# Will this change to a Trainium2 kernel pass its check?

The kernel runs 3 model parts in a row (gptneo, difft, gpt2xl) on the 8 cores of one Trainium2 chip. It is written with Tile and Bass and kept as a source tree under src/, which a build step joins into one file. The check builds it, runs it in the instruction-level simulator with the race detector on, and compares the outputs with a reference. The source before the change passes.

## The change

~~~diff
--- a/src/common/sems.py
+++ b/src/common/sems.py
@@ -6,7 +6,7 @@
     "at_pe", "at_v", "at_x",
     "ex_pe", "ex_v", "ex_a",
     "res", "res_pe", "fin",
-    "cut_pe", "cut_v", "cut_a", "tab_pe", "tab_v",
+    "cut_v", "tab_pe", "tab_v",
     "hc", "rt_v", "ds_pe", "ds_v", "ds_x", "ds_w", "dw_pe", "dw_v", "dm_a", "sg_a",
     "in_v", "in_a", "q_v", "xa_pe", "xa_v", "xa_a", "f_v", "f_a", "f_r",
     "tx0", "tx1", "txh0", "txh1", "txy", "txx",
--- a/src/difft/plan.py
+++ b/src/difft/plan.py
@@ -48,7 +48,8 @@
         *(Load("d_w" + n, getattr(m, "d_w" + n)[:], matrix(k, n), gate) for n in "qkv"), Load("d_wo", m.d_wo[:], matrix(k, "o", E), gate),
     ]
 def gate_loads(k, gate):
-    return [Load("d_gate", k.m.d_gate[:], matrix(k, "mgate"), gate), Load("d_up", k.m.d_up[:], matrix(k, "mup"), gate)]
-def down_load(k, gate):
-    return [Load("d_dn", k.m.d_dn[:], matrix(k, "mdown"), gate)]
+    return [Load("d_gate", k.m.d_gate[:], matrix(k, "mgate"), gate)]
+def ffn_loads(k, gate):
+    gate = [*gate, (k.s.ag_i1, 16)]
+    return [Load("d_up", k.m.d_up[:], matrix(k, "mup"), gate), Load("d_dn", k.m.d_dn[:], matrix(k, "mdown"), gate)]
 
--- a/src/difft/prep.py
+++ b/src/difft/prep.py
@@ -1,22 +1,23 @@
-from src.common.ctx import ACT, ALU, BF16
+from src.common.ctx import ACT, ALU, BF16, G
 from src.common.stream import landed
 from src.difft.config import CUT, E, MIX_GAIN, T
 from src.loads import J
 def cut(k, at, n):
-    m, s, dve = k.m, k.s, k.dve
+    m, s, dve, b = k.m, k.s, k.dve, n % G
     lam = m.lamc[:].rearrange("p (i j) -> p i j", j=2)
     dve.tensor_tensor(out=m.lamp[:], in0=lam[:, :, 0], in1=lam[:, :, 1], op=ALU.mult).then_inc(s.cut_v, 1)
     k.pe.wait_ge(s.cut_v, 1)
-    k.pe.matmul(k.bank[7][:, :2], m.ones[:E, :], m.lamp[:], start=True, stop=True).then_inc(s.cut_pe, 1)
-    k.act.wait_ge(s.cut_pe, 1)
-    k.act.activation(out=m.lame[:], in_=k.bank[7][:, :2], func=ACT.Exp).then_inc(s.cut_a, 1)
-    dve.wait_ge(s.cut_a, 1)
+    k.pe.wait_ge(s.gfree[b], n // G)
+    k.pe.matmul(k.bank[b][:, :2], m.ones[:E, :], m.lamp[:], start=True, stop=True).then_inc(s.gfull[b], 1)
+    k.act.wait_ge(s.gfull[b], n // G + 1)
+    k.act.activation(out=m.lame[:], in_=k.bank[b][:, :2], func=ACT.Exp).then_inc(s.gfree[b], 1)
+    dve.wait_ge(s.gfree[b], n // G + 1)
     dve.memset(m.cutv[:], 1.0).then_inc(s.cut_v, 1)
     dve.wait_ge(s.cut_v, 2)
     dve.scalar_tensor_tensor(
         out=m.cutv[:, 1:2], in0=m.lame[:, 1:2], scalar=-CUT, in1=m.lame[:, 0:1], op0=ALU.add, op1=ALU.subtract
     ).then_inc(s.cut_v, 1)
-    k.pe.wait_ge(s.cut_a, 1)
+    return n + 1
 def tables(k, at, n):
     m, s, pe, dve = k.m, k.s, k.pe, k.dve
     for name in ("cos0", "cos1", "sin0", "sin1"):
--- a/src/gpt2xl/plan.py
+++ b/src/gpt2xl/plan.py
@@ -11,12 +11,12 @@
             t[r, 2 * (A * r + i) + 1, i] = 1
         t[r, :, A] = r == 7
     return t.reshape(8 * 128, 8)
-def matrices(k, keys, qkv, out, up, down):
+def matrices(k, keys, qkv, out):
     arena.row(k, keys, ("x_k", [128, B * 2, 128], BF16))
     arena.row(k, qkv, ("x_wq", [P, C, COLS], BF16), ("x_wk", [P, C, COLS], BF16), ("x_wv", [P, C, COLS], BF16))
     arena.row(k, qkv, ("x_v", [128, B * 2, 128], BF16))
-    arena.row(k, up, ("x_up", [P, C, HID], BF16))
-    arena.row(k, down, ("x_dn", [128, M, D], BF16))
+    arena.row(k, keys, ("x_up", [P, C, HID], BF16))
+    arena.row(k, qkv, ("x_dn", [128, M, D], BF16))
     return arena.row(k, out, ("x_wo", [128, HP, D], BF16), ("yrow", [80, 2048], BF16))
 def work(k, at):
     at = arena.row(k, at, ("xo", [16, 1536], BF16))
@@ -57,9 +57,10 @@
     return cache(k, "k", k.m.x_k[:], gate)
 def value_load(k, gate):
     return cache(k, "v", k.m.x_v[:], gate)
-def up_load(k, gate):
-    return tall("x_up", k.m.x_up[:], rows(k, "up"), gate)
-def down_loads(k, gate):
+def up_load(k):
+    return tall("x_up", k.m.x_up[:], rows(k, "up"), [(k.s.xa_pe, 1)])
+def down_loads(k):
+    gate = [(k.s.xa_pe, 4)]
     down = k.ins["gpt2xl_w_down"]
     return [
         Load("x_dn", k.m.x_dn[:, : M - 1, :], down[: HID - LAST, :].rearrange("(c p) n -> p c n", p=128), gate),
--- a/src/gptneo/exchange.py
+++ b/src/gptneo/exchange.py
@@ -13,9 +13,10 @@
     m, s = k.m, k.s
     e, q = E[f"o{g}"], Q[f"o{g}"]
     x = m.res[:, :, tokens(g)]
+    if e == 0:
+        k.pe.wait_ge(s.res, 2)
+        k.dve.wait_ge(s.res, 2)
     ps = own.fold(k, e, (getattr(s, f"a2a_o{g}"), exchange.SENDERS), [m.recv[:, t, :] for t in GROUPS[g]], m.sel16, 128, C, A)
-    if e == 0:
-        k.dve.wait_ge(s.res, 2)
     own.add(k, e, x, ps, x)
     own.sums(k, e, q, x, 128, C, mean=True)
 def attn_norm(k, at, n, g, load):
--- a/src/layout.py
+++ b/src/layout.py
@@ -45,7 +45,7 @@
     qkv = dplan.attention(k, front)
     first = qkv + 24576
     ends = [dplan.first(k, first) - up, dplan.gates(k, up) - down, dplan.work(k, down) - end]
-    ends.append(xplan.matrices(k, front, qkv, first, up, gather) - up)
+    ends.append(xplan.matrices(k, front, qkv, first) - up)
     ends.append(xplan.work(k, down + 12800) - end)
     print("layout", end, k.nc.sbuf_usable_end - k.base - end, ends)
     assert max(ends) <= 0
--- a/src/order.py
+++ b/src/order.py
@@ -1,4 +1,4 @@
-ROWS = ("o0", "o1", "o2", "d0", "d1", "p0", "d2", "e0", "p1", "p2", "x0", "e1", "e2", "x1")
+ROWS = ("o0", "o1", "o2", "d0", "d1", "p0", "d2", "e0", "p1", "p2", "e1", "x0", "e2", "x1")
 E = {name: i for i, name in enumerate(ROWS)}
 Q = {name: i for i, name in enumerate(r for r in ROWS if r[0] != "e" and r != "x1")}
 
--- a/src/schedule.py
+++ b/src/schedule.py
@@ -54,23 +54,25 @@
         if t == 2:
             for i in range(1, 7):
                 steps.insert(2 * i, (consts.vectors, i))
-            steps += [(consts.settle,), (dprep.cut,)]
+            steps.append((consts.settle,))
         if t == 3:
             steps.insert(3, (own_in.load, 0))
             steps.insert(8, (own_in.load, 1))
         steps = [s for s in steps if len(s) == 1 or s[0] is consts.vectors or 0 <= s[1] < neo.T]
+        if t == 3:
+            steps.insert(10, (exchange.attn_fold, 0))
         if t == 4:
-            steps.insert(0, (exchange.attn_fold, 0))
-            steps.insert(5, (exchange.attn_norm, 0, False))
+            steps = [
+                (qkv.queries, 4), (exchange.attn_norm, 0, False), (qkv.keys, 4), (attn.scores, 3), (qkv.values, 4), (attn.weights, 3), (attn.mix, 3), (oproj.tile, 3)
+            ]
         n = go(k, at, n, *steps)
     return n
 def feed(k, at, n):
     up, down = (lambda g, j: (ffn.up, g, j)), (lambda g, u: (ffn.down, g, u))
     n = go(
-        k, at, n, (attn.scores, 4), (attn.weights, 4), (attn.mix, 4), up(0, 0), (oproj.tile, 4), (load, dplan.attention_loads, ("o", 4)),
-        (load, xplan.qkv_loads, ("o", 4)), up(0, 1), up(0, 2), (exchange.attn_fold, 1), up(0, 3),
-        (exchange.attn_norm, 1, True), down(0, 0), down(0, 1), (exchange.attn_fold, 2), down(0, 2), down(0, 3), (exchange.attn_norm, 2, True),
-        *(down(0, u) for u in range(4, 8)),
+        k, at, n, (attn.scores, 4), (dprep.cut,), up(0, 0), (attn.weights, 4), up(0, 1), (attn.mix, 4), up(0, 2), (oproj.tile, 4),
+        (load, dplan.attention_loads, ("o", 4)), (load, xplan.qkv_loads, ("o", 4)), (exchange.attn_fold, 1), up(0, 3), (exchange.attn_norm, 1, True),
+        down(0, 0), down(0, 1), down(0, 2), (exchange.attn_fold, 2), down(0, 3), down(0, 4), (exchange.attn_norm, 2, True), *(down(0, u) for u in range(5, 8)),
     )
     n = go(
         k, at, n, *(up(1, j) for j in range(4)), (dex.enter_fold, 0), down(1, 0), (dex.enter_norm, 0, True), *(down(1, u) for u in range(1, 4)),
@@ -81,7 +83,7 @@
         k, at, n, (dqkv.heads, 0, q), (dqkv.heads, 0, kk), (dqkv.turn, 0, q), (dqkv.values, 0), (dqkv.turn, 0, kk), up(2, 0), (own.fetch,),
         (dattn.scores, 0), (dattn.weights, 0), up(2, 1), (dattn.turn, 0), up(2, 2), (own.fetch,), (dattn.mix, 0), up(2, 3),
         (load, dplan.gate_loads, ("up", 2)), (dattn.out, 0), down(2, 0), (doproj.tile, 0), (dex.enter_fold, 1), down(2, 1),
-        (dex.enter_norm, 1, True), down(2, 2), down(2, 3), (load, dplan.down_load, ("dn", 2)), (load, xplan.out_load, ("do", 0)),
+        (dex.enter_norm, 1, True), down(2, 2), down(2, 3), (load, dplan.ffn_loads, ("dn", 2)), (load, xplan.out_load, ("do", 0)),
     )
 def difft(k, at, n):
     q, kk = 0, 1
@@ -96,16 +98,13 @@
         k, at, n, (dqkv.heads, 2, q), (dqkv.heads, 2, kk), (dqkv.turn, 2, q), (dqkv.values, 2), (dqkv.turn, 2, kk), (dex.fold_out, 0), (xenter.send,),
         (dattn.scores, 3), (rows.publish, 0, k.m.y0T[:], E["d2"], k.y0s[:, :, :]), (dattn.weights, 3), (dattn.turn, 3), (dattn.mix, 3),
         (dex.attn_fold, 1), (dattn.out, 3), (doproj.tile, 3), (load, xplan.key_load, ("do", 3)), (dex.attn_norm, 1, False), (xenter.norm, False),
-        (xenter.pick,), (xqkv.project,), (load, xplan.value_load, ("xq",)), (dex.attn_fold, 2), (dex.attn_norm, 2, False),
-        *((xkeys.turn, u) for u in range(12)),
+        (xenter.pick,), (xqkv.project,), (load, xplan.value_load, ("xq",)), (dex.attn_fold, 2), (dex.attn_norm, 2, False), *(up(1, c) for c in range(4)),
     )
-    n = go(
-        k, at, n, up(1, 0), (xattn.scores,), up(1, 1), (xattn.softmax,), up(1, 2), up(1, 3), (xattn.mix,), down(1, 0), (xblocks.oproj,),
-        (rows.arrived, 0), down(1, 1), down(1, 2), (xex.attn_out,), *(down(1, u) for u in range(3, 6)), *(up(2, c) for c in range(4)),
-    )
-    end = [(k.s.gfree[at["gu", 2, 3] % G], at["gu", 2, 3] // G + 1)]
+    keys = lambda first: [(xkeys.turn, u) for u in range(first, first + 4)]
     return go(
-        k, at, n, (load, lambda k: xplan.up_load(k, end)), (dex.fold_out, 1), down(2, 0), down(2, 1), down(2, 2), (load, xplan.down_loads, ("gd", 2)),
+        k, at, n, *keys(0), down(1, 0), down(1, 1), *keys(4), down(1, 2), down(1, 3), *keys(8), down(1, 4), (xattn.scores,), (load, xplan.up_load),
+        down(1, 5), (xattn.softmax,), up(2, 0), up(2, 1), (own.fetch,), (xattn.mix,), (load, xplan.down_loads), up(2, 2), (xblocks.oproj,), up(2, 3),
+        (rows.arrived, 0), (dex.fold_out, 1), down(2, 0), (xex.attn_out,), down(2, 1), down(2, 2),
     )
 def gpt2xl(k, at, n):
     go(
~~~

## Review

The diff moves exchange.attn_fold for group 0 to step 10 of the t == 3 list and reorders feed and difft steps. Starting from the src/schedule.py hunk: in which order do own_in.load, attn_fold and the later steps stand before the change?

~~~text
$ cat -n src/schedule.py | sed -n '36,115p'
36	    return n
37	def load(k, at, n, make, *slots):
38	    stream.issue(k, J, make(k, *([(k.s.gfull[at[j] % G], at[j] // G + 1)] for j in slots)))
39	def front(k, at):
40	    first, rest = plan.loads(k, consts.loads(k))
41	    stream.issue(k, J, first)
42	    k.pid = k.sp.partition_id()
43	    stream.issue(k, J, rest(dplan.small(k) + xplan.small(k)))
44	    k.act.preload_act_table_set(own.TABLE)
45	    consts.fill(k)
46	    n = go(k, at, 0, (norm_in.stats, 0))
47	    consts.build(k)
48	    n = go(k, at, n, (norm_in.scale, 0), (norm_in.turn, 0, 0), (norm_in.turn, 0, 1))
49	    for t in range(neo.T):
50	        steps = [
51	            (norm_in.stats, t + 1), (qkv.queries, t), (attn.scores, t - 1), (norm_in.scale, t + 1), (qkv.keys, t), (norm_in.turn, t + 1, 0),
52	            (attn.weights, t - 1), (qkv.values, t), (attn.mix, t - 1), (norm_in.turn, t + 1, 1), (oproj.tile, t - 1),
53	        ]
54	        if t == 2:
55	            for i in range(1, 7):
56	                steps.insert(2 * i, (consts.vectors, i))
57	            steps += [(consts.settle,), (dprep.cut,)]
58	        if t == 3:
59	            steps.insert(3, (own_in.load, 0))
60	            steps.insert(8, (own_in.load, 1))
61	        steps = [s for s in steps if len(s) == 1 or s[0] is consts.vectors or 0 <= s[1] < neo.T]
62	        if t == 4:
63	            steps.insert(0, (exchange.attn_fold, 0))
64	            steps.insert(5, (exchange.attn_norm, 0, False))
65	        n = go(k, at, n, *steps)
66	    return n
67	def feed(k, at, n):
68	    up, down = (lambda g, j: (ffn.up, g, j)), (lambda g, u: (ffn.down, g, u))
69	    n = go(
70	        k, at, n, (attn.scores, 4), (attn.weights, 4), (attn.mix, 4), up(0, 0), (oproj.tile, 4), (load, dplan.attention_loads, ("o", 4)),
71	        (load, xplan.qkv_loads, ("o", 4)), up(0, 1), up(0, 2), (exchange.attn_fold, 1), up(0, 3),
72	        (exchange.attn_norm, 1, True), down(0, 0), down(0, 1), (exchange.attn_fold, 2), down(0, 2), down(0, 3), (exchange.attn_norm, 2, True),
73	        *(down(0, u) for u in range(4, 8)),
74	    )
75	    n = go(
76	        k, at, n, *(up(1, j) for j in range(4)), (dex.enter_fold, 0), down(1, 0), (dex.enter_norm, 0, True), *(down(1, u) for u in range(1, 4)),
77	        (dprep.tables,), *(down(1, u) for u in range(4, 8)),
78	    )
79	    q, kk = 0, 1
80	    return go(
81	        k, at, n, (dqkv.heads, 0, q), (dqkv.heads, 0, kk), (dqkv.turn, 0, q), (dqkv.values, 0), (dqkv.turn, 0, kk), up(2, 0), (own.fetch,),
82	        (dattn.scores, 0), (dattn.weights, 0), up(2, 1), (dattn.turn, 0), up(2, 2), (own.fetch,), (dattn.mix, 0), up(2, 3),
83	        (load, dplan.gate_loads, ("up", 2)), (dattn.out, 0), down(2, 0), (doproj.tile, 0), (dex.enter_fold, 1), down(2, 1),
84	        (dex.enter_norm, 1, True), down(2, 2), down(2, 3), (load, dplan.down_load, ("dn", 2)), (load, xplan.out_load, ("do", 0)),
85	    )
86	def difft(k, at, n):
87	    q, kk = 0, 1
88	    up, down = (lambda g, c: (dffn.up, g, c)), (lambda g, u: (dffn.down, g, u))
89	    n = go(
90	        k, at, n, (dex.attn_fold, 0), (dex.attn_norm, 0, True), (dqkv.heads, 1, q), (dqkv.heads, 1, kk), (dqkv.turn, 1, q), (dex.enter_fold, 2),
91	        (dqkv.values, 1), (dqkv.turn, 1, kk), (dex.enter_norm, 2, False), (dattn.scores, 1), up(0, 0), (dattn.weights, 1), (dattn.turn, 1),
92	        (own.fetch,), (dattn.scores, 2), up(0, 1), (own.fetch,), (dattn.mix, 1), (dattn.weights, 2), up(0, 2), (dattn.out, 1), (doproj.tile, 1),
93	        (dattn.turn, 2), up(0, 3), (own.fetch,), (dattn.mix, 2), down(0, 0), down(0, 1), down(0, 2), (dattn.out, 2), (doproj.tile, 2),
94	    )
95	    n = go(
96	        k, at, n, (dqkv.heads, 2, q), (dqkv.heads, 2, kk), (dqkv.turn, 2, q), (dqkv.values, 2), (dqkv.turn, 2, kk), (dex.fold_out, 0), (xenter.send,),
97	        (dattn.scores, 3), (rows.publish, 0, k.m.y0T[:], E["d2"], k.y0s[:, :, :]), (dattn.weights, 3), (dattn.turn, 3), (dattn.mix, 3),
98	        (dex.attn_fold, 1), (dattn.out, 3), (doproj.tile, 3), (load, xplan.key_load, ("do", 3)), (dex.attn_norm, 1, False), (xenter.norm, False),
99	        (xenter.pick,), (xqkv.project,), (load, xplan.value_load, ("xq",)), (dex.attn_fold, 2), (dex.attn_norm, 2, False),
100	        *((xkeys.turn, u) for u in range(12)),
101	    )
102	    n = go(
103	        k, at, n, up(1, 0), (xattn.scores,), up(1, 1), (xattn.softmax,), up(1, 2), up(1, 3), (xattn.mix,), down(1, 0), (xblocks.oproj,),
104	        (rows.arrived, 0), down(1, 1), down(1, 2), (xex.attn_out,), *(down(1, u) for u in range(3, 6)), *(up(2, c) for c in range(4)),
105	    )
106	    end = [(k.s.gfree[at["gu", 2, 3] % G], at["gu", 2, 3] // G + 1)]
107	    return go(
108	        k, at, n, (load, lambda k: xplan.up_load(k, end)), (dex.fold_out, 1), down(2, 0), down(2, 1), down(2, 2), (load, xplan.down_loads, ("gd", 2)),
109	    )
110	def gpt2xl(k, at, n):
111	    go(
112	        k, at, n, (xblocks.up,), (dex.fold_out, 2), (rows.publish, 1, k.m.y1T[:], E["e2"], k.y1s[:, :, :]), (xblocks.down,), (rows.arrived, 1),
113	        (xex.fold_out,), (rows.publish, 2, k.m.y2T[:], E["x1"], k.y2s[:, :, :]), (rows.arrived, 2),
114	    )
~~~

Lines 51-64 show attn_fold 0 at t == 4 index 0; the change puts it at index 10 of the t == 3 list, before (attn.mix, 2) and (oproj.tile, 2). From the src/gptneo/exchange.py hunk: which buffers and semaphores does attn_fold use?

~~~text
$ cat -n src/gptneo/exchange.py | sed -n '1,60p'
1	from src.common import exchange, own, rows
2	from src.common.ctx import ALU
3	from src.gptneo.config import A, B_DOWN, B_M, C, D, G_M, GROUPS
4	from src.order import E, Q
5	def tokens(g):
6	    return slice(GROUPS[g][0] * A, (GROUPS[g][-1] + 1) * A)
7	def send(k, g, x, n, rx):
8	    rows.complete(k.pool, k, n)
9	    src, read = exchange.buffer(k, x)
10	    t0, nt = GROUPS[g][0], len(GROUPS[g])
11	    exchange.scatter_rows(k, src[:, :nt, :], k.m.recv[:, t0 : t0 + nt, :], rx, read, A)
12	def attn_fold(k, at, n, g):
13	    m, s = k.m, k.s
14	    e, q = E[f"o{g}"], Q[f"o{g}"]
15	    x = m.res[:, :, tokens(g)]
16	    ps = own.fold(k, e, (getattr(s, f"a2a_o{g}"), exchange.SENDERS), [m.recv[:, t, :] for t in GROUPS[g]], m.sel16, 128, C, A)
17	    if e == 0:
18	        k.dve.wait_ge(s.res, 2)
19	    own.add(k, e, x, ps, x)
20	    own.sums(k, e, q, x, 128, C, mean=True)
21	def attn_norm(k, at, n, g, load):
22	    m, s = k.m, k.s
23	    e, q = E[f"o{g}"], Q[f"o{g}"]
24	    x = m.res[:, :, tokens(g)]
25	    w = x.shape[2]
26	    own.rstd(k, e, q, w, 128, D, True, load)
27	    h, sent = own.buffer(k, q)
28	    own.apply(k, e, q, h[:, : C * w].rearrange("p (c t) -> p c t", c=C), x, 128, C, m.vc1[:, G_M : G_M + C], m.vc1[:, B_M : B_M + C], mean=True)
29	    bias = m.vc1[:, B_DOWN : B_DOWN + C].unsqueeze(2).to_broadcast([128, C, w])
30	    k.dve.tensor_tensor(out=x, in0=x, in1=bias, op=ALU.add).then_inc(s.res, 1)
31	    k.pool.wait_ge(s.ex_v, own.DVE * (e + 1))
32	    exchange.gather(k, h[:, : C * w], hT(k, g).rearrange("p r c t -> p r (c t)"), getattr(s, f"ag_h{g}"), sent)
33	def hT(k, g):
34	    return (k.m.hT0, k.m.hT1, k.m.hT2)[g][:]
~~~

The schedule lines leave open what own_in.load and own.fold share. From names in src/schedule.py and the diff: where are s.res and res_pe set or waited on in src/?

~~~text
$ grep -rnE '\bs\.res\b|res_pe|cut_pe|cut_a|ag_i1|xa_pe|def fold|GROUPS|\bSENDERS|down_load|up_load|cut_v|at_x|"ag_' src
src/gptneo/own_in.py:11:        pe.wait_ge(s.res, 1)
src/gptneo/own_in.py:16:    last.then_inc(s.res_pe, 1)
src/gptneo/own_in.py:17:    dve.wait_ge(s.res_pe, half + 1)
src/gptneo/own_in.py:19:    dve.tensor_tensor(out=m.res[:, half * 8 : half * 8 + 8, :], in0=ps, in1=bias, op=ALU.add).then_inc(s.res, 1)
src/gptneo/config.py:7:GROUPS = ((0, 1), (2, 3), (4,))
src/gptneo/attn.py:13:    pe.wait_ge(s.at_x, 2 * t)
src/gptneo/attn.py:24:    dve.wait_ge(s.at_x, 2 * t)
src/gptneo/attn.py:30:        ).then_inc(s.at_x, 1)
src/gptneo/attn.py:34:    dve.wait_ge(s.at_x, 2 * t + 2)
src/gptneo/ffn.py:4:from src.gptneo.config import A, B_UP, C, GROUPS, M
src/gptneo/ffn.py:12:    nt = len(GROUPS[g])
src/gptneo/ffn.py:16:        pe.wait_ge(getattr(s, f"ag_h{g}"), 16)
src/gptneo/ffn.py:57:    if u == 4 * len(GROUPS[g]) - 1:
src/gptneo/exchange.py:3:from src.gptneo.config import A, B_DOWN, B_M, C, D, G_M, GROUPS
src/gptneo/exchange.py:6:    return slice(GROUPS[g][0] * A, (GROUPS[g][-1] + 1) * A)
src/gptneo/exchange.py:10:    t0, nt = GROUPS[g][0], len(GROUPS[g])
src/gptneo/exchange.py:16:    ps = own.fold(k, e, (getattr(s, f"a2a_o{g}"), exchange.SENDERS), [m.recv[:, t, :] for t in GROUPS[g]], m.sel16, 128, C, A)
src/gptneo/exchange.py:18:        k.dve.wait_ge(s.res, 2)
src/gptneo/exchange.py:30:    k.dve.tensor_tensor(out=x, in0=x, in1=bias, op=ALU.add).then_inc(s.res, 1)
src/gptneo/exchange.py:32:    exchange.gather(k, h[:, : C * w], hT(k, g).rearrange("p r c t -> p r (c t)"), getattr(s, f"ag_h{g}"), sent)
src/gptneo/out.py:2:from src.gptneo.config import A, C, GROUPS
src/gptneo/out.py:5:def fold(k, g):
src/gptneo/out.py:9:    ps = own.fold(k, e, (getattr(s, f"a2a_d{g}"), exchange.SENDERS), [m.recv[:, t, :] for t in GROUPS[g]], m.sel16, 128, C, A)
src/gptneo/out.py:10:    k.dve.wait_ge(s.res, 3 + g)
src/gptneo/oproj.py:4:from src.gptneo.config import GROUP_OF, GROUPS, H
src/gptneo/oproj.py:11:    part = exchange.buffer(k, E[f"o{g}"])[0][:, t - GROUPS[g][0], :]
src/gptneo/oproj.py:25:    if t == GROUPS[g][-1]:
src/schedule.py:84:        (dex.enter_norm, 1, True), down(2, 2), down(2, 3), (load, dplan.down_load, ("dn", 2)), (load, xplan.out_load, ("do", 0)),
src/schedule.py:108:        k, at, n, (load, lambda k: xplan.up_load(k, end)), (dex.fold_out, 1), down(2, 0), down(2, 1), down(2, 2), (load, xplan.down_loads, ("gd", 2)),
src/common/rows.py:45:    k.pool.wait_ge(getattr(k.s, f"rx_y{i}"), exchange.SENDERS)
src/common/own.py:11:def fold(k, e, rx, parts, sel, p, chunks, a, alone=False):
src/common/exchange.py:1:SENDERS, READ = 16, 16
src/common/sems.py:6:    "at_pe", "at_v", "at_x",
src/common/sems.py:8:    "res", "res_pe", "fin",
src/common/sems.py:9:    "cut_pe", "cut_v", "cut_a", "tab_pe", "tab_v",
src/common/sems.py:11:    "in_v", "in_a", "q_v", "xa_pe", "xa_v", "xa_a", "f_v", "f_a", "f_r",
src/common/sems.py:16:    "a2a_o0", "a2a_o1", "a2a_o2", "ag_h0", "ag_h1", "ag_h2", "a2a_d0", "a2a_d1", "a2a_d2",
src/common/sems.py:17:    "ag_i0", "ag_i1", "ag_i2", "a2a_p0", "a2a_p1", "a2a_p2", "ag_f0", "ag_f1", "ag_f2", "a2a_e0", "a2a_e1", "a2a_e2",
src/common/sems.py:18:    "ag_x", "a2a_x0", "ag_g", "a2a_x1",
src/difft/config.py:7:GROUPS = ((0,), (1, 2), (3,))
(88 lines in all)
~~~

attn_fold 0 needs s.res at 2 (exchange.py line 18); src/gptneo/own_in.py lines 11-19 raise it, and group 0 is tiles 0 and 1 (config.py line 7). Following that grep: which PSUM memory and which engine waits does own_in.load use?

~~~text
$ cat -n src/gptneo/own_in.py | sed -n '1,24p'
1	from src.common.ctx import ALU, BF16
2	from src.common.stream import landed
3	from src.gptneo.config import A, B_O, C, T
4	from src.loads import J
5	def load(k, at, n, half):
6	    m, s, pe, dve = k.m, k.s, k.pe, k.dve
7	    if half == 0:
8	        for t in range(T):
9	            landed(pe, k, J[f"own{t}"])
10	    else:
11	        pe.wait_ge(s.res, 1)
12	    ps = k.bank[7][:].bitcast(BF16)[:, : 8 * T * A].rearrange("p (c t) -> p c t", c=8)
13	    for j in range(8):
14	        c = half * 8 + j
15	        last = pe.transpose(ps[:, j, :], m.xrow[: T * A, c * 128 : c * 128 + 128], m.identb[: T * A, : T * A])
16	    last.then_inc(s.res_pe, 1)
17	    dve.wait_ge(s.res_pe, half + 1)
18	    bias = m.vc1[:, B_O + half * 8 : B_O + half * 8 + 8].unsqueeze(2).to_broadcast([128, 8, T * A])
19	    dve.tensor_tensor(out=m.res[:, half * 8 : half * 8 + 8, :], in0=ps, in1=bias, op=ALU.add).then_inc(s.res, 1)
~~~

Whether own.fold shares PSUM with own_in.load was not shown by the lines before. From the own.fold call at exchange.py line 16 and its definition at src/common/own.py line 11: which PSUM columns, slots and waits does fold use on each engine?

~~~text
$ cat -n src/common/own.py | sed -n '1,80p'
1	from src.common.ctx import ACT, ALU, AX
2	PE, DVE, NORM = 2, 10, 3
3	TABLE = "natural_log_exp_and_others"
4	def fetch(k, at, n):
5	    k.act.preload_act_table_set(TABLE)
6	def buffer(k, q):
7	    h, sent = ((k.m.hown0, k.s.txh0), (k.m.hown1, k.s.txh1))[q % 2]
8	    if q >= 2:
9	        k.dve.wait_ge(sent, 16 * (q // 2))
10	    return h, sent
11	def fold(k, e, rx, parts, sel, p, chunks, a, alone=False):
12	    pe, s = k.pe, k.s
13	    pe.wait_ge(*rx)
14	    if e:
15	        pe.wait_ge(s.ex_v, DVE * e - 3)
16	    n = len(parts)
17	    out = k.bank[7][:p, : chunks * n * a].rearrange("p (c t) -> p c t", c=chunks)
18	    for t, rows in enumerate(parts):
19	        for c in range(chunks):
20	            last = pe.matmul(out[:, c, t * a : t * a + a], rows[:, c * p : c * p + p], sel, start=True, stop=True)
21	    last.then_inc(s.ex_pe, PE if alone else 1)
22	    return out
23	def add(k, e, out, psum, res, alone=False):
24	    k.dve.wait_ge(k.s.ex_pe, PE * e + 1)
25	    k.dve.tensor_tensor(out=out, in0=res, in1=psum, op=ALU.add).then_inc(k.s.ex_v, DVE if alone else 1)
26	def sums(k, e, q, x, p, chunks, mean):
27	    s, act, dve, m = k.s, k.act, k.dve, k.m
28	    n = x.shape[2]
29	    sq = m.ex_sq[:p, : chunks * n].rearrange("p (c t) -> p c t", c=chunks)
30	    act.wait_ge(s.ex_v, DVE * e + 1)
31	    act.activation(out=sq, in_=x, func=ACT.Square).then_inc(s.ex_a, 1)
32	    dve.wait_ge(s.ex_v, DVE * e + 1)
33	    if mean:
34	        dve.tensor_reduce(out=m.ex_st[:p, :n], in_=x.rearrange("p c t -> p t c"), axis=AX.X, op=ALU.add)
35	    dve.wait_ge(s.ex_a, NORM * q + 1)
36	    dve.tensor_reduce(out=m.ex_st[:p, n : 2 * n], in_=sq.rearrange("p c t -> p t c"), axis=AX.X, op=ALU.add).then_inc(s.ex_v, 1)
37	def rstd(k, e, q, n, p, width, mean, load):
38	    s, act, dve, pe, m = k.s, k.act, k.dve, k.pe, k.m
39	    pe.wait_ge(s.ex_v, DVE * e + 2)
40	    lo = 0 if mean else n
41	    pe.matmul(k.bank[7][:p, lo : 2 * n], m.ones[:p, :p], m.ex_st[:p, lo : 2 * n], start=True, stop=True).then_inc(s.ex_pe, 1)
42	    if load:
43	        act.preload_act_table_set(TABLE)
44	    if mean:
45	        dve.wait_ge(s.ex_pe, PE * e + 2)
46	        dve.tensor_scalar(out=m.ex_mm[:p, : 2 * n], in0=k.bank[7][:p, : 2 * n], scalar1=1.0 / width, scalar2=None, op0=ALU.mult).then_inc(s.ex_v, 1)
47	        dve.wait_ge(s.ex_v, DVE * e + 3)
48	        dve.tensor_tensor(out=m.ex_var[:p, :n], in0=m.ex_mm[:p, :n], in1=m.ex_mm[:p, :n], op=ALU.mult).then_inc(s.ex_v, 1)
49	        dve.wait_ge(s.ex_v, DVE * e + 4)
50	        dve.tensor_tensor(out=m.ex_var[:p, :n], in0=m.ex_mm[:p, n : 2 * n], in1=m.ex_var[:p, :n], op=ALU.subtract).then_inc(s.ex_v, 1)
51	        act.wait_ge(s.ex_v, DVE * e + 5)
52	        src, scale = m.ex_var[:p, :n], 1.0
53	    else:
54	        act.wait_ge(s.ex_pe, PE * e + 2)
55	        src, scale = k.bank[7][:p, n : 2 * n], 1.0 / width
56	    act.activation(out=m.ex_ln[:p, :n], in_=src, func=ACT.Ln, scale=scale, bias=m.eps[:p, 0:1]).then_inc(s.ex_a, 1)
57	    act.wait_ge(s.ex_a, NORM * q + 2)
58	    act.activation(out=m.ex_rs[:p, :n], in_=m.ex_ln[:p, :n], func=ACT.Exp, scale=-0.5).then_inc(s.ex_a, 1)
59	def apply(k, e, q, h, x, p, chunks, gain, bias=None, mean=False):
60	    s, dve, m = k.s, k.dve, k.m
61	    n = x.shape[2]
62	    shape = [p, chunks, n]
63	    over_c = lambda ap: ap.unsqueeze(1).to_broadcast(shape)
64	    over_t = lambda ap: ap.unsqueeze(2).to_broadcast(shape)
65	    ta = m.ex_ta[:p, : chunks * n].rearrange("p (c t) -> p c t", c=chunks)
66	    tb = m.ex_sq[:p, : chunks * n].rearrange("p (c t) -> p c t", c=chunks)
67	    if mean:
68	        dve.tensor_tensor(out=ta, in0=x, in1=over_c(m.ex_mm[:p, :n]), op=ALU.subtract).then_inc(s.ex_v, 1)
69	        dve.wait_ge(s.ex_v, DVE * e + 6)
70	        dve.wait_ge(s.ex_a, NORM * q + 3)
71	        dve.tensor_tensor(out=tb, in0=ta, in1=over_c(m.ex_rs[:p, :n]), op=ALU.mult).then_inc(s.ex_v, 1)
72	        dve.wait_ge(s.ex_v, DVE * e + 7)
73	        dve.tensor_tensor(out=ta, in0=tb, in1=over_t(gain), op=ALU.mult).then_inc(s.ex_v, 1)
74	        dve.wait_ge(s.ex_v, DVE * e + 8)
75	        dve.tensor_tensor(out=h, in0=ta, in1=over_t(bias), op=ALU.add).then_inc(s.ex_v, 2)
76	    else:
77	        dve.wait_ge(s.ex_a, NORM * q + 3)
78	        dve.tensor_tensor(out=ta, in0=x, in1=over_c(m.ex_rs[:p, :n]), op=ALU.mult).then_inc(s.ex_v, 5)
79	        dve.wait_ge(s.ex_v, DVE * e + 7)
80	        dve.tensor_tensor(out=h, in0=ta, in1=over_t(gain), op=ALU.mult).then_inc(s.ex_v, 3)
~~~

own.py line 17 and own_in.py line 12 both place PSUM in bank 7; the added PE wait s.res 2 precedes the fold matmuls. The t == 4 hunk also puts (qkv.keys, 4) ahead of (attn.scores, 3). From the attn.py grep lines: which key, query and value buffers does attn read?

~~~text
$ cat -n src/gptneo/attn.py | sed -n '1,70p'
1	from src.common.ctx import ACT, ALU, AX, BF16, G
2	from src.gptneo.config import E, H, SCALE
3	def span(t):
4	    first = max(0, t - 2)
5	    return first, t - first + 1
6	def scores(k, at, n, t):
7	    nq = at["qk", t]
8	    m, s, pe, act, dve = k.m, k.s, k.pe, k.act, k.dve
9	    q = (m.q0, m.q1)[t % 2]
10	    first, nk = span(t)
11	    w = nk * 128
12	    pe.wait_ge(s.gfree[nq % G], nq // G + 1)
13	    pe.wait_ge(s.at_x, 2 * t)
14	    for hh in range(H):
15	        out = k.bank[4 + hh]
16	        pe.matmul(out[:, :w], q[:, hh, :], m.kT[:, hh, first * 128 : first * 128 + w], start=True, stop=False)
17	        if nk == 3:
18	            pe.matmul(out[:, :128], m.identb[:], m.maskf[:], start=False, stop=False)
19	        pe.matmul(out[:, w - 128 : w], m.identb[:], m.maskd[:], start=False, stop=True).then_inc(s.at_pe, 1)
20	    for hh in range(H):
21	        dve.wait_ge(s.at_pe, 3 * t + 1 + hh)
22	        dve.reduce_max(out=m.mx[:, hh : hh + 1], in_=k.bank[4 + hh][:, :w], axis=AX.X).then_inc(s.at_v, 1)
23	    dve.wait_ge(s.at_v, 7 * t + 2)
24	    dve.wait_ge(s.at_x, 2 * t)
25	    dve.tensor_scalar(out=m.nm[:], in0=m.mx[:], scalar1=-SCALE, scalar2=None, op0=ALU.mult).then_inc(s.at_v, 1)
26	    act.wait_ge(s.at_v, 7 * t + 3)
27	    for hh in range(H):
28	        act.activation(
29	            out=m.p[:, hh, :w], in_=k.bank[4 + hh][:, :w], func=ACT.Exp, scale=SCALE, bias=m.nm[:, hh : hh + 1], accum_out=m.rs[:, hh : hh + 1]
30	        ).then_inc(s.at_x, 1)
31	def weights(k, at, n, t):
32	    m, s, pe, dve = k.m, k.s, k.pe, k.dve
33	    nk = span(t)[1]
34	    dve.wait_ge(s.at_x, 2 * t + 2)
35	    dve.reciprocal(out=m.ri[:], in_=m.rs[:]).then_inc(s.at_v, 1)
36	    dve.wait_ge(s.at_v, 7 * t + 4)
37	    for hh in range(H):
38	        p = m.p[:, hh, : nk * 128]
39	        dve.tensor_scalar(out=p, in0=p, scalar1=m.ri[:, hh : hh + 1], scalar2=None, op0=ALU.mult).then_inc(s.at_v, 1)
40	    pe.wait_ge(s.at_v, 7 * t + 6)
41	    pT = k.bank[6][:].bitcast(BF16)
42	    for hh in range(H):
43	        for j in range(nk):
44	            col = (hh * 3 + j) * 128
45	            last = pe.transpose(pT[:, col : col + 128], m.p[:, hh, j * 128 : j * 128 + 128], m.identb[:])
46	    last.then_inc(s.at_pe, 1)
47	    dve.wait_ge(s.at_pe, 3 * t + 3)
48	    if t:
49	        mix_1 = at["mix", t - 1]
50	        dve.wait_ge(s.gfull[mix_1 % G], mix_1 // G + 1)
51	    dve.tensor_copy(
52	        out=m.pT[:, :, :nk, :], in_=pT[:, : H * 384].rearrange("p (h j q) -> p h j q", h=H, j=3)[:, :, :nk, :]
53	    ).then_inc(s.at_v, 1)
54	def mix(k, at, n, t):
55	    at["mix", t] = n
56	    nv = at["v", t]
57	    m, s, pe, act = k.m, k.s, k.pe, k.act
58	    out = (m.mix0, m.mix1)[t % 2]
59	    first, nk = span(t)
60	    b = n % G
61	    pe.wait_ge(s.at_v, 7 * t + 7)
62	    pe.wait_ge(s.gfree[nv % G], nv // G + 1)
63	    pe.wait_ge(s.gfree[b], n // G)
64	    for hh in range(H):
65	        for j in range(nk):
66	            last = pe.matmul(
67	                k.bank[b][:, hh * 128 : hh * 128 + 128], m.v[:, first + j, hh * E : hh * E + E], m.pT[:, hh, j, :], start=j == 0, stop=j == nk - 1
68	            )
69	    last.then_inc(s.gfull[b], 1)
70	    act.wait_ge(s.gfull[b], n // G + 1)
~~~

attn.py lines 9-16 show q0/q1 alternating and m.kT read from a column range, with scores in banks 4 and 5; line 41 puts pT in bank 6. The diff takes cut out of bank 7 before own_in.load. From k.bank in those lines: who else uses banks 4 to 7 near there?

~~~text
$ grep -rnE 'bank\[([4-7]|[0-9a-z]+ [+])|k\.bank =|^G =|G = [0-9]|xa_pe|down = k.ins|HID =|^B =|^C =|^M =|^D, |^D =' src
src/gptneo/own_in.py:12:    ps = k.bank[7][:].bitcast(BF16)[:, : 8 * T * A].rearrange("p (c t) -> p c t", c=8)
src/gptneo/config.py:4:M = 8
src/gptneo/attn.py:15:        out = k.bank[4 + hh]
src/gptneo/attn.py:22:        dve.reduce_max(out=m.mx[:, hh : hh + 1], in_=k.bank[4 + hh][:, :w], axis=AX.X).then_inc(s.at_v, 1)
src/gptneo/attn.py:29:            out=m.p[:, hh, :w], in_=k.bank[4 + hh][:, :w], func=ACT.Exp, scale=SCALE, bias=m.nm[:, hh : hh + 1], accum_out=m.rs[:, hh : hh + 1]
src/gptneo/attn.py:41:    pT = k.bank[6][:].bitcast(BF16)
src/common/ctx.py:9:G = 4
src/common/arena.py:15:    k.bank = [k.nc.alloc_psum_tensor(f"bank{b}", [128, 512], F32) for b in range(8)]
src/common/stream.py:1:RING = 12
src/common/consts.py:67:    ps = k.bank[7][:].bitcast(BF16)[:width, :n]
src/common/own.py:17:    out = k.bank[7][:p, : chunks * n * a].rearrange("p (c t) -> p c t", c=chunks)
src/common/own.py:41:    pe.matmul(k.bank[7][:p, lo : 2 * n], m.ones[:p, :p], m.ex_st[:p, lo : 2 * n], start=True, stop=True).then_inc(s.ex_pe, 1)
src/common/own.py:46:        dve.tensor_scalar(out=m.ex_mm[:p, : 2 * n], in0=k.bank[7][:p, : 2 * n], scalar1=1.0 / width, scalar2=None, op0=ALU.mult).then_inc(s.ex_v, 1)
src/common/own.py:55:        src, scale = k.bank[7][:p, n : 2 * n], 1.0 / width
src/common/sems.py:11:    "in_v", "in_a", "q_v", "xa_pe", "xa_v", "xa_a", "f_v", "f_a", "f_r",
src/difft/config.py:4:M = 4
src/difft/attn.py:15:        out = k.bank[4 + hh]
src/difft/attn.py:20:        dve.reduce_max(out=st("mx")[:, hh : hh + 1], in_=k.bank[4 + hh][:, :w], axis=AX.X).then_inc(s.ds_v, 1)
src/difft/attn.py:28:            out=p[:, hh, :w], in_=k.bank[4 + hh][:, :w], func=ACT.Exp, scale=SCALE, bias=st("nm")[:, hh : hh + 1], accum_out=st("rs")[:, hh : hh + 1]
src/difft/attn.py:45:    pT = k.bank[6][:].bitcast(BF16)
src/difft/prep.py:10:    k.pe.matmul(k.bank[7][:, :2], m.ones[:E, :], m.lamp[:], start=True, stop=True).then_inc(s.cut_pe, 1)
src/difft/prep.py:12:    k.act.activation(out=m.lame[:], in_=k.bank[7][:, :2], func=ACT.Exp).then_inc(s.cut_a, 1)
src/difft/prep.py:24:    ps = k.bank[6][:].bitcast(BF16)
src/gpt2xl/attn.py:17:            last = pe.matmul(k.bank[4 + sp][:, b * 8 : b * 8 + 8], m.x_k[:, b * 2 + sp, :], m.qd[:, b, :, :], start=True, stop=True)
src/gpt2xl/attn.py:18:    last.then_inc(s.xa_pe, 1)
src/gpt2xl/attn.py:20:        eng.wait_ge(s.xa_pe, 1)
src/gpt2xl/attn.py:24:            src = k.bank[4 + sp][q, : B * 8].rearrange("p (b h u) -> p h u b", h=H, u=2)[:, h]
src/gpt2xl/attn.py:31:        pe.transpose(k.bank[6][:B, u * S : u * S + S], m.x_s[:, u, :], m.ident[:])
src/gpt2xl/attn.py:33:        last = pe.matmul(k.bank[4][:B, hp * 2 : hp * 2 + 2], m.kd[:, hp, :], m.hsel[:], start=True, stop=True)
src/gpt2xl/attn.py:34:    last.then_inc(s.xa_pe, 1)
src/gpt2xl/attn.py:37:    past = k.bank[6][:B, :].rearrange("b (u h t) -> b h u t", u=4, h=H)
src/gpt2xl/attn.py:38:    me = k.bank[4][:B, :H]
src/gpt2xl/attn.py:39:    dve.wait_ge(s.xa_pe, 2)
src/gpt2xl/attn.py:67:    pT = k.bank[5][:].bitcast(BF16)
src/gpt2xl/attn.py:74:    last.then_inc(s.xa_pe, 1)
src/gpt2xl/attn.py:76:        eng.wait_ge(s.xa_pe, 3)
src/gpt2xl/attn.py:92:            last = pe.matmul(k.bank[4][:, b * 8 : b * 8 + 8], m.x_v[:, b * 2 + sp, :], rhs, start=sp == 0, stop=sp == 1)
src/gpt2xl/attn.py:93:    last.then_inc(s.xa_pe, 1)
src/gpt2xl/attn.py:96:        eng.wait_ge(s.xa_pe, 4)
src/gpt2xl/attn.py:97:        copy(out=m.x_x[q, :, :], in_=k.bank[4][q, : B * 8].rearrange("p (b u h) -> p u h b", u=2, h=H)[:, half]).then_inc(sem, 1)
(45 lines in all)
~~~

That grep shows src/common/consts.py line 67 in bank 7 and xa_pe raised at gpt2xl/attn.py lines 18, 34, 74, 93, after the x_k and x_v matmuls. own_in.load 0 waits for nothing on bank 7; with cut's waits gone, what holds it behind the reader of consts' bank 7 data?

~~~text
$ cat -n src/common/consts.py | sed -n '50,110p'
50	    calls = (
51	        None, (m.vrow1, [J[v] for v in ("b_o", "g_m", "b_m", "b_down", "b_up")], m.vc1[:, 32:]), (m.vrow2, [J["d_g_a"], J["d_g_m"]], m.vc2[:]),
52	        (m.lamr, [J["lam"]], m.lamc[:]), (m.vrow3, x("g_a", "b_a", "b_o", "g_m", "b_m", "b_down"), m.vc3[:]),
53	        (m.vrow4, x("b_q", "b_k", "b_v", "b_up"), m.vc4[:]), (m.vrow5, x("b_last"), m.vc5[:]),
54	    )
55	    columns(k, i, calls[i][0][:], *calls[i][1:])
56	def settle(k, at, n):
57	    landed(k.dve, k, J["x_core"])
58	    k.dve.tensor_copy(out=k.m.selown[:], in_=k.m.x_core[:, : k.m.selown.shape[1]]).then_inc(k.s.cst_v, 1)
59	    for eng in (k.pe, k.act, k.pool, k.dve):
60	        eng.wait_ge(k.s.cst_v, 10)
61	def columns(k, i, rows, loaded, out):
62	    n, width = rows.shape
63	    for j in loaded:
64	        landed(k.pe, k, j)
65	    if i:
66	        k.pe.wait_ge(k.s.cst_v, 2 + i)
67	    ps = k.bank[7][:].bitcast(BF16)[:width, :n]
68	    k.pe.transpose(ps, rows, k.m.identb[:n, :n]).then_inc(k.s.cst_pe, 1)
69	    k.dve.wait_ge(k.s.cst_pe, i + 1)
70	    k.dve.tensor_copy(out=out, in_=ps).then_inc(k.s.cst_v, 1)
~~~

consts.py lines 58-60 and 65-70 make PE wait cst_v 10 in settle, past each column copy out of bank 7; that holds own_in.load. From the gpt2xl/plan.py and layout.py hunks: how large are x_up and x_dn, and how does go take returned n?

~~~text
$ grep -rnE 'front\b.*=|= .*\(k, front|arena\.row\(k.*"(x_(up|dn|wo|wq|k|v)|d_(wq|wo|gate|up|dn))"|"d_w|^([A-Z]+, )*[A-Z]+ = [0-9]|def go|n = .* or n|is None|def row|nc\.alloc_sb|up, down|gather =|"(mup|mgate|mdown)"' src
src/gptneo/config.py:2:T, D, C = 5, 2048, 16
src/gptneo/config.py:3:H, E = 2, 128
src/gptneo/config.py:4:M = 8
src/gptneo/config.py:5:A = 16
src/gptneo/config.py:6:SCALE = 0.0884
src/gptneo/plan.py:18:def ffn(k, up, down):
src/schedule.py:32:def go(k, at, n, *steps):
src/schedule.py:35:        n = n if after is None else after
src/schedule.py:68:    up, down = (lambda g, j: (ffn.up, g, j)), (lambda g, u: (ffn.down, g, u))
src/schedule.py:88:    up, down = (lambda g, c: (dffn.up, g, c)), (lambda g, u: (dffn.down, g, u))
src/common/ctx.py:8:CORES = 8
src/common/ctx.py:9:G = 4
src/common/ctx.py:10:EPS = 1e-05
src/common/arena.py:6:    t = k.nc.alloc_sbuf_tensor_at(name, list(shape), dtype, offset=k.base + offset)
src/common/arena.py:10:def row(k, offset, *specs):
src/common/stream.py:1:RING = 12
src/common/own.py:2:PE, DVE, NORM = 2, 10, 3
src/common/exchange.py:1:SENDERS, READ = 16, 16
src/difft/config.py:2:T, D, C = 4, 1536, 12
src/difft/config.py:3:H, E, V = 2, 96, 192
src/difft/config.py:4:M = 4
src/difft/config.py:5:A = 16
src/difft/config.py:6:SCALE = 0.102062073
src/difft/config.py:11:    **{f"difft_w_{n}": (None, ALL) for n in ("q", "k", "v", "mgate", "mup")},
src/difft/plan.py:8:        ("d_wq", [128, C, H * E], BF16), ("d_wk", [128, C, H * E], BF16), ("d_wv", [128, C, V], BF16), ("d_wo", [E, H, D], BF16),
src/difft/plan.py:48:        *(Load("d_w" + n, getattr(m, "d_w" + n)[:], matrix(k, n), gate) for n in "qkv"), Load("d_wo", m.d_wo[:], matrix(k, "o", E), gate),
src/difft/plan.py:51:    return [Load("d_gate", k.m.d_gate[:], matrix(k, "mgate"), gate), Load("d_up", k.m.d_up[:], matrix(k, "mup"), gate)]
src/difft/plan.py:53:    return [Load("d_dn", k.m.d_dn[:], matrix(k, "mdown"), gate)]
src/difft/qkv.py:17:        landed(pe, k, J[("d_wq", "d_wk")[part]])
src/difft/qkv.py:48:        landed(pe, k, J["d_wv"])
src/difft/oproj.py:17:        landed(pe, k, J["d_wo"])
src/layout.py:33:    gather = arena.row(k, recv, ("recv", [128, 5, 2048], BF16))
src/layout.py:36:    front = arena.row(
src/layout.py:43:    up = nplan.front(k, front)
src/layout.py:45:    qkv = dplan.attention(k, front)
src/loads.py:6:    "cos0", "cos1", "sin0", "sin1", "g_h", "d_wq", "d_wk", "d_wv", "d_wo", "x_wq", "x_wq_4", "x_wk", "x_wk_4", "x_wv", "x_wv_4",
src/gpt2xl/config.py:2:B, D, P, C = 48, 1600, 100, 16
src/gpt2xl/config.py:3:H, E, HP = 4, 64, 2
src/gpt2xl/config.py:5:S = 128
src/gpt2xl/config.py:6:HID, M = 800, 7
(51 lines in all)
~~~

The grep gives x_up 16 x 800 x 2 = 25600 bytes and x_dn 7 x 1600 x 2 = 22400 below qkv + 24576; go keeps n when a step returns None. Following the difft/plan.py lines and layout.py line 45: how far is qkv from front?

~~~text
$ cat -n src/difft/plan.py | sed -n '1,54p'
1	from src.common import arena
2	from src.common.ctx import BF16, F32
3	from src.common.stream import Load
4	from src.difft.config import C, D, E, H, M, T, V
5	def attention(k, at):
6	    return arena.row(
7	        k, at,
8	        ("d_wq", [128, C, H * E], BF16), ("d_wk", [128, C, H * E], BF16), ("d_wv", [128, C, V], BF16), ("d_wo", [E, H, D], BF16),
9	        ("cs", [E, 2, T * 128], BF16), ("d_k", [E, H, T * 128], BF16), ("d_v", [128, T, V], BF16),
10	        ("ghb", [128, V], F32), ("csr", [128, 2, T, 2, 48], BF16), ("ghr", [128, V], BF16),
11	    )
12	def first(k, at):
13	    return arena.row(
14	        k, at,
15	        ("hc_0", [128, C, 1, 128], BF16), ("d_q_0", [E, H, 128], BF16), ("qb_0", [E, 2, H, 128], BF16), ("rt1_0", [E, 256], F32), ("rt2_0", [E, 256], F32),
16	        ("d_p_0", [128, H, 128], BF16), ("d_pT_0", [128, 1, 128], BF16), ("d_sq_0", [128, V], BF16), ("d_mix_0", [128, V], BF16), ("d_mixT_0", [E, H, 128], BF16),
17	        ("d_st_0", [128, 16], F32),
18	    )
19	def gates(k, at):
20	    return arena.row(
21	        k, at,
22	        ("d_gate", [128, C, M * 128], BF16), ("d_up", [128, C, M * 128], BF16), ("sg0", [128, 256], F32), ("sg1", [128, 256], F32),
23	        ("y1T", [128, C, T * 16], BF16), ("rt1_1", [E, 512], F32), ("rt2_1", [E, 512], F32),
24	    )
25	def work(k, at):
26	    return arena.row(
27	        k, at,
28	        ("d_dn", [128, M, D], BF16), ("hc_1", [128, C, 2, 128], BF16), ("d_q_1", [E, H, T * 128], BF16), ("qb_1", [E, 2, H, 256], BF16),
29	        ("d_p_1", [128, H, 512], BF16), ("d_p_2", [128, H, 512], BF16), ("d_pT_1", [128, T, 128], BF16), ("d_sq_1", [128, V], BF16),
30	        ("d_mix_1", [128, V], BF16), ("d_mix_2", [128, V], BF16), ("d_mixT_1", [E, H, 128], BF16), ("d_mixT_2", [E, H, 128], BF16),
31	        ("d_st_1", [128, 16], F32), ("d_st_2", [128, 16], F32),
32	    )
33	def single(k, name, i):
34	    return getattr(k.m, f"{name}_{min(i, 1)}")
35	def double(k, name, i):
36	    return getattr(k.m, f"{name}_{2 - i % 2 if i else 0}")
37	def small(k):
38	    i, m = k.ins, k.m
39	    row = lambda name, at: Load("d_" + name, m.vrow2[at : at + C, :], i["difft_" + name].rearrange("(c p) -> c p", p=128))
40	    return [row("g_a", 0), row("g_m", C), Load("lam", m.lamr[:], i["difft_lam"][:, :])]
41	def matrix(k, name, p=128):
42	    return k.ins["difft_w_" + name].rearrange("(c p) n -> p c n", p=p)
43	def attention_loads(k, gate):
44	    i, m = k.ins, k.m
45	    turn = lambda name, j, half: Load(f"{name}{half}", m.csr[:, j, :, half, :], i["difft_" + name].rearrange("(t p) f -> p t f", p=128), gate)
46	    return [
47	        turn("cos", 0, 0), turn("cos", 0, 1), turn("sin", 1, 0), turn("sin", 1, 1), Load("g_h", m.ghr[:], i["difft_g_h"][:].partition_broadcast(128), gate),
48	        *(Load("d_w" + n, getattr(m, "d_w" + n)[:], matrix(k, n), gate) for n in "qkv"), Load("d_wo", m.d_wo[:], matrix(k, "o", E), gate),
49	    ]
50	def gate_loads(k, gate):
51	    return [Load("d_gate", k.m.d_gate[:], matrix(k, "mgate"), gate), Load("d_up", k.m.d_up[:], matrix(k, "mup"), gate)]
52	def down_load(k, gate):
53	    return [Load("d_dn", k.m.d_dn[:], matrix(k, "mdown"), gate)]
~~~

Plan lines 8-10 sum to 4608 x 3 + 6144 + 2048 x 2 + 1536 + 768 + 1536 + 384 = 28288, so x_up ends below qkv. The moved folds, attn_norm 0 and cut write ex_sq, res, hown and lamp at other places in the order than before. From the layout.py lines: which tiles share bytes with those?

~~~text
$ cat -n src/layout.py | sed -n '1,54p'
1	from src.common import arena, consts, sems
2	from src.common.ctx import BF16, F32
3	from src.difft import config as dif
4	from src.difft import plan as dplan
5	from src.gpt2xl import config as xl
6	from src.gpt2xl import plan as xplan
7	from src.gptneo import config as neo
8	from src.gptneo import plan as nplan
9	def take(k):
10	    sems.take(k)
11	    place(k)
12	    arena.banks(k)
13	    consts.views(k)
14	def place(k):
15	    k.base = (k.nc.sbuf_usable_end - k.nc.sbuf_bytes_remaining + 31) // 32 * 32
16	    part = arena.row(
17	        k, 0,
18	        ("cb", [128, consts.COLS], BF16), ("ident", [128, 128], F32), ("hsel", [128, 2], F32), ("ones", [128, 128], F32), ("eps", [128, 1], F32),
19	        ("vc1", [128, neo.VECS], F32), ("vc2", [128, dif.VECS], F32), ("vc3", [xl.P, xl.VECS], F32), ("vc4", [128, xl.VECS4], F32), ("vc5", [xl.LAST, 1], F32),
20	        ("lamc", [dif.E, 4], F32), ("lamp", [dif.E, 2], F32), ("lame", [128, 2], F32), ("cutv", [128, 2], F32),
21	        ("x_core", [128, 8], F32), ("selown", [128, xl.A], BF16), ("x3", [128, xl.D], BF16),
22	        ("ex_sq", [128, 512], F32), ("ex_ta", [128, 512], F32), ("ex_st", [128, 64], F32), ("ex_mm", [128, 64], F32),
23	        ("ex_var", [128, 32], F32), ("ex_ln", [128, 32], F32), ("ex_rs", [128, 32], F32), ("hown0", [128, 512], BF16), ("hown1", [128, 512], BF16),
24	        ("res", [128, neo.C, neo.T * neo.A], F32), ("y0T", [128, neo.C, neo.T * neo.A], BF16),
25	    )
26	    recv = arena.row(k, part, ("part0", [128, 2, 2048], BF16), ("part1", [128, 2, 2048], BF16))
27	    arena.row(k, part, ("cst", [128, consts.COLS], F32), ("vrow0", [32, 128], BF16))
28	    arena.row(
29	        k, recv + 16384,
30	        ("vrow1", [neo.VECS - 32, 128], BF16), ("vrow2", [dif.VECS, 128], BF16), ("lamr", [4, dif.E], BF16),
31	        ("vrow3", [xl.VECS, xl.P], BF16), ("vrow4", [xl.VECS4, 128], BF16), ("vrow5", [1, xl.LAST], BF16),
32	    )
33	    gather = arena.row(k, recv, ("recv", [128, 5, 2048], BF16))
34	    arena.row(k, recv + 1024, ("d_recv", [128, 5, dif.D], BF16))
35	    arena.row(k, recv + 16384, ("x_recv", [xl.B, xl.D], BF16))
36	    front = arena.row(
37	        k, gather, ("hT0", [128, 8, 16, 32], BF16), ("hT1", [128, 8, 16, 32], BF16), ("hT2", [128, 8, 16, 16], BF16), ("hid", [128, 8, 2, 128], BF16)
38	    )
39	    arena.row(k, gather + 12288, ("xrow", [80, 2048], BF16))
40	    arena.row(k, gather + 4096, ("d_h0", [128, 8, 12, 16], BF16))
41	    arena.row(k, gather + 8192, ("d_h1", [128, 8, 12, 32], BF16))
42	    arena.row(k, gather + 16384, ("d_h2", [128, 8, 12, 16], BF16))
43	    up = nplan.front(k, front)
44	    down, end = nplan.ffn(k, up, up + 32768)
45	    qkv = dplan.attention(k, front)
46	    first = qkv + 24576
47	    ends = [dplan.first(k, first) - up, dplan.gates(k, up) - down, dplan.work(k, down) - end]
48	    ends.append(xplan.matrices(k, front, qkv, first, up, gather) - up)
49	    ends.append(xplan.work(k, down + 12800) - end)
50	    print("layout", end, k.nc.sbuf_usable_end - k.base - end, ends)
51	    assert max(ends) <= 0
~~~

layout.py lines 18-24 keep lamp, ex_sq, hown and res in a row without another row at that offset; xrow (gather + 12288) meets hT1, not hT0 (8192 bytes). From the feed hunk and ffn.py lines 12-16: on which banks, tiles and waits does the earlier ffn.up run?

~~~text
$ cat -n src/gptneo/ffn.py | sed -n '1,62p'
1	from src.common import exchange, rows
2	from src.common.ctx import ACT, G
3	from src.common.stream import landed
4	from src.gptneo.config import A, B_UP, C, GROUPS, M
5	from src.gptneo.exchange import hT, send
6	from src.loads import J
7	from src.order import E
8	UP = M // 2
9	def up(k, at, n, g, j):
10	    m, s, pe, act = k.m, k.s, k.pe, k.act
11	    h = hT(k, g)
12	    nt = len(GROUPS[g])
13	    w = nt * 128
14	    b = n % G
15	    if j == 0:
16	        pe.wait_ge(getattr(s, f"ag_h{g}"), 16)
17	    if g == 0 and j == 0:
18	        landed(pe, k, J["up0"])
19	        landed(pe, k, J["up1"])
20	    pe.wait_ge(s.gfree[b], n // G)
21	    for i in range(2):
22	        col = (2 * j + i) * 128
23	        out = k.bank[b][:, i * w : i * w + w].rearrange("p (r t) -> p r t", r=8)
24	        for c in range(C):
25	            last = pe.matmul(out, m.up[:, c, col : col + 128], h[:, :, c, :], start=c == 0, stop=c == C - 1)
26	    last.then_inc(s.gfull[b], 1)
27	    if j == 0 and g:
28	        act.wait_ge(s.gfull[at["dn", g - 1] % G], at["dn", g - 1] // G + 1)
29	    act.wait_ge(s.gfull[b], n // G + 1)
30	    for i in range(2):
31	        c = 2 * j + i
32	        last = act.activation(
33	            out=m.hid[:, c, :nt, :].rearrange("p t (r a) -> p r t a", a=A),
34	            in_=k.bank[b][:, i * w : i * w + w].rearrange("p (r t a) -> p r t a", r=8, t=nt),
35	            func=ACT.Gelu_apprx_tanh, bias=m.vc1[:, B_UP + c : B_UP + c + 1],
36	        )
37	    last.then_inc(s.gfree[b], 1)
38	    at["up", g] = n
39	    return n + 1
40	def down(k, at, n, g, u):
41	    m, s, pe = k.m, k.s, k.pe
42	    i, cb = u // 4, u % 4
43	    nup = at["up", g]
44	    part, after = exchange.buffer(k, E[f"d{g}"])[0], exchange.free(k, E[f"d{g}"])
45	    b = n % G
46	    if i == 0 and cb == 0:
47	        pe.wait_ge(s.gfree[nup % G], nup // G + 1)
48	        if g == 0:
49	            landed(pe, k, J["dn0"])
50	            landed(pe, k, J["dn1"])
51	    pe.wait_ge(s.gfree[b], n // G)
52	    for c in range(M):
53	        last = pe.matmul(k.bank[b][:], m.hid[:, c, i, :], m.dn[:, c, cb * 512 : cb * 512 + 512], start=c == 0, stop=c == M - 1)
54	    last.then_inc(s.gfull[b], 1)
55	    rows.evacuate(k, n, part[:, i, cb * 512 : cb * 512 + 512], 512, after)
56	    at["dn", g] = n
57	    if u == 4 * len(GROUPS[g]) - 1:
58	        send(k, g, E[f"d{g}"], n, getattr(s, f"a2a_d{g}"))
59	    return n + 1
~~~

ffn.py lines 14-37 show up in a G-ring bank, writing hid under gfull and gfree, so attention banks 4 to 6 stay untouched. exchange.buffer, exchange.free, nplan.front and the gptneo oproj drain were not read.

## Verdict

1. The change moves attn_fold 0 into t == 3, cut into the G ring, swaps e1 and x0, and relocates x_up and x_dn.
2. Bank 7 weighs most: own_in.load (own_in.py 12-19) and own.fold (own.py 17) share it, and fold waits on ex_v only if e is nonzero. The new PE wait s.res 2 precedes the e == 0 matmuls, and res reaches 2 only after the second bias add has read the bank. Before own_in, settle makes PE wait cst_v 10, past the copies in consts.py 65-70. That holds own_in.load without cut's waits.
3. Group 0 is tiles 0 and 1, so tile 2 is not needed; the steps that send it stand earlier. No wait cycle was seen.
4. cut waits gfree n // G, raises gfull and gfree once each and returns n + 1, which go accepts (schedule.py 35). Counts stay paired.
5. Scores 3 read q1 and kT columns below tile 4; queries 4 and keys 4 likely write q0 and the last columns (qkv.py unread).
6. x_up takes 25600 of 28288 bytes, gated on xa_pe 1 after the x_k matmuls; x_dn takes 22400 of 24576, gated on xa_pe 4 after the x_v matmuls.
7. E follows the new fold order. Send-buffer parity, the ag_i1 count and queue, and the gptneo front tiles remain open, with low weight.

Forecast: passes.

## The check

~~~text
tile_stack_gptneo_difft_gpt2xl.py: 40 modules, 1718 lines
Relative error of output 0 in the simulator: 4.188e-03
Relative error of output 1 in the simulator: 6.013e-03
Relative error of output 2 in the simulator: 7.322e-03
1 passed
~~~

## What the pass rests on

The check passed. own_in.py line 19 reads bank 7 on DVE and raises s.res; attn_fold 0 now follows (own_in.load, 1) and (qkv.values, 3). Do the waits of src/gptneo/qkv.py already hold PE behind that DVE read without s.res?

~~~text
$ grep -rnE 'def |wait_ge|then_inc|landed|return|dve\.|act\.' src/gptneo/qkv.py
2:from src.common.stream import landed
5:def heads(k, t, part, n):
9:        landed(pe, k, J[("wq", "wk")[part]])
14:    return last
15:def queries(k, at, n, t):
19:        pe.wait_ge(s.gfree[j % G], j // G + 1)
21:        pe.wait_ge(s.gfree[n % G], n // G)
23:    return n + 1
24:def keys(k, at, n, t):
28:    heads(k, t, 1, n).then_inc(s.gfull[n % G], 1)
31:        act.wait_ge(s.at_pe, 3 * (t - 2) + 2)
32:    act.wait_ge(s.gfull[n % G], n // G + 1)
33:    act.activation(out=q[:].rearrange("p h e -> p (h e)"), in_=bank[:, : H * 128], func=ACT.Copy)
34:    act.activation(
36:    ).then_inc(s.gfree[n % G], 1)
37:def values(k, at, n, t):
43:        landed(pe, k, J["wv"])
45:        pe.wait_ge(s.gfree[b], n // G)
48:    last.then_inc(s.gfull[b], 1)
49:    dve.wait_ge(s.gfull[b], n // G + 1)
50:    dve.tensor_copy(out=m.v[:, t, :], in_=k.bank[b][:, : H * E]).then_inc(s.gfree[b], 1)
51:    return n + 1
~~~

qkv.py line 45 shows that (qkv.values, 3) makes PE wait for gfree of an earlier holder of its bank, and line 50 drains values 3 on DVE without PE awaiting it. No PE wait on the second bias add was seen there. Does removing the PE wait s.res 2 alone fail?

The added PE wait s.res 2 in attn_fold keeps the e == 0 fold matmuls out of bank 7 until the second own_in.load bias add on DVE has read its transposes from that bank. own.fold waits on ex_v only for nonzero e, and the a2a_o0 arrivals do not include a wait for that bias add. Without that wait PE can write fold sums over bank 7 while DVE still reads it, so the race detector should report a data race in PSUM between the fold matmul and the own_in tensor_tensor.

~~~diff
--- a/src/gptneo/exchange.py
+++ b/src/gptneo/exchange.py
@@ -14,7 +14,6 @@
     e, q = E[f"o{g}"], Q[f"o{g}"]
     x = m.res[:, :, tokens(g)]
     if e == 0:
-        k.pe.wait_ge(s.res, 2)
         k.dve.wait_ge(s.res, 2)
     ps = own.fold(k, e, (getattr(s, f"a2a_o{g}"), exchange.SENDERS), [m.recv[:, t, :] for t in GROUPS[g]], m.sel16, 128, C, A)
     own.add(k, e, x, ps, x)
~~~

The build should succeed and the simulator run should fail with a RaceCondition on bank 7, between the PE fold matmul of attn_fold 0 and the DVE read in own_in.load half 1.

~~~text
tile_stack_gptneo_difft_gpt2xl.py: 40 modules, 1717 lines
E   concourse.bass_interp.WorkerRaceCondition: Worker process crashed during simulation: 2 (exit code 1), 4 (exit code 1)
E   Worker 2 raised bass_rust.PsumBankConflict: PSUM bank conflict (core 1): PE WRITE(bank7) and the earlier DVE READ(bank7) both use PSUM bank 7, partitions 0-31, and nothing orders them: the earlier instruction is DVE instruction #105 and engine PE is only synchronized with DVE instructions through #103. Two engines may not access one 2048-byte PSUM bank within the same 32-partition quadrant at the same time, reads included and whether or not their bytes overlap (here partitions 0-127 on DVE and 0-127 on PE): the bank is one single-ported RAM per partition and the hardware does not arbitrate. On trn2 the NEFF runs to completion and NRT reports TRAINIUM_NC_ERROR_TYPE_PSUM_COLLISION (NRT_EXEC_COMPLETED_WITH_ERR, code 1004), a colliding read can return corrupted data and a colliding Activation or DVE write is mostly dropped; measured for every pairing of a PE write, an Activation read or write and a DVE read or write in one block, clean across quadrants and across banks. Order the two with a semaphore wait, or put them on different banks. (neuron-cc's scheduler fences such pairs, in a
E   Prior Instruction I-1169 : DVE TensorTensor wait:S[res_pe]>=2 out=[dt.float32@timed_kernel/res_120_set+640:[[1280, 128], [1, 640]]] in=[dt.bfloat16@bank7_set:[[1024, 128], [1, 640]], dt.float32@timed_kernel/vc1_99_set+40:[[104, 128], [1, 8], [0, 80]]] op=AluOpType.add  update:S[res]++1 layer=timed_kernel
E   Current Instruction I-1191 :  PE Matmult wait:S[a2a_o0]>=16 out=[dt.float32@bank7_set:[[512, 128], [1, 16]]] in=[dt.bfloat16@timed_kernel/cb_94_set+384:[[810, 128], [1, 16]], dt.bfloat16@timed_kernel/recv_132_set:[[10240, 128], [1, 128]]] start_tensor_calc=True stop_tensor_calc=True tile_size=(128, 128) tile_position=(0, 0)  layer=timed_kernel
E   Prior READ AP: PhysicalAccessPattern(ap=[[1024, 128], [1, 640]], offset=0, dtype=dt.bfloat16, dynamic_ap_info=None, memref='bank7', memsetref='bank7_set', shape_register=None, bass_ap=None)
E   Current WRITE AP: PhysicalAccessPattern(ap=[[512, 128], [1, 16]], offset=0, dtype=dt.float32, dynamic_ap_info=None, memref='bank7', memsetref='bank7_set', shape_register=None, bass_ap=None)
E   Prior Instruction Traceback:
E     File "test_sim_stack_gptneo_difft_gpt2xl.py", line 1161, in test_tile_stack_gptneo_difft_gpt2xl
E       _rtest()
E     File "test_sim_stack_gptneo_difft_gpt2xl.py", line 867, in test_tile_stack_gptneo_difft_gpt2xl
E       _ret = tile_stack_gptneo_difft_gpt2xl_kernel(tc, ins, outs)
E     File "src/main.py:9, in tile_stack_gptneo_difft_gpt2xl_kernel
E       schedule__run(common_ctx__Ctx(tc, ins, outs))
E     File "src/schedule.py:26, in schedule__run
E       n = schedule__front(k, at)
E     File "src/schedule.py:68, in schedule__front
E       n = schedule__go(k, at, n, *steps)
E     File "src/schedule.py:34, in schedule__go
E       after = step(k, at, n, *args)
E     File "src/gptneo/own_in.py:19, in gptneo_own_in__load
E       dve.tensor_tensor(out=m.res[:, half * 8 : half * 8 + 8, :], in0=ps, in1=bias, op=common_ctx__ALU.add).then_inc(s.res, 1)
E   Current Instruction Traceback:
E     File "test_sim_stack_gptneo_difft_gpt2xl.py", line 1161, in test_tile_stack_gptneo_difft_gpt2xl
E       _rtest()
E     File "test_sim_stack_gptneo_difft_gpt2xl.py", line 867, in test_tile_stack_gptneo_difft_gpt2xl
E       _ret = tile_stack_gptneo_difft_gpt2xl_kernel(tc, ins, outs)
E     File "src/main.py:9, in tile_stack_gptneo_difft_gpt2xl_kernel
E       schedule__run(common_ctx__Ctx(tc, ins, outs))
E     File "src/schedule.py:26, in schedule__run
E       n = schedule__front(k, at)
E     File "src/schedule.py:68, in schedule__front
E       n = schedule__go(k, at, n, *steps)
E     File "src/schedule.py:34, in schedule__go
E       after = step(k, at, n, *args)
E     File "src/gptneo/exchange.py:18, in gptneo_exchange__attn_fold
E       ps = common_own__fold(k, e, (getattr(s, f"a2a_o{g}"), common_exchange__SENDERS), [m.recv[:, t, :] for t in gptneo_config__GROUPS[g]], m.sel16, 128, gptneo_config__C, gptneo_config__A)
E     File "src/common/own.py:20, in common_own__fold
E       last = pe.matmul(out[:, c, t * a : t * a + a], rows[:, c * p : c * p + p], sel, start=True, stop=True)
E   (The other workers' errors are in this exception's `raised`, and on stderr.)
1 failed
~~~

## Why

In src/gptneo/own_in.py, load transposes into bank 7 on PE; DVE reads that bank and raises s.res at line 19. The change moves attn_fold 0 into t == 3, after both loads, and own.fold writes bank 7 from PE. In src/gptneo/exchange.py the added PE wait for s.res at 2 stands before those matmuls, and the check passed. Removing that wait alone failed: worker 2 raised PsumBankConflict on bank 7, with PE synchronized with DVE only through #103 while the read was #105. The runs do not isolate the other parts of the change, nor what ordered the two at the old place. At the start of t == 4, attn_fold 0 passed with no PE wait of its own for s.res; inside t == 3 it passed with one and failed without.

Read before the verdict: src/schedule.py:36-115, src/gptneo/exchange.py:1-60, src/gptneo/own_in.py:1-24, src/common/own.py:1-80, src/gptneo/attn.py:1-70, src/common/consts.py:50-110, src/difft/plan.py:1-54, src/layout.py:1-54, src/gptneo/ffn.py:1-62.
